# Will this change to a Trainium2 kernel pass its check?

The kernel runs 3 model parts in a row (whispd, granmoe, helium) on the 8 cores of one Trainium2 chip. It is written with Tile and Bass and kept as a source tree under src/, which a build step joins into one file. The check builds it, runs it in the instruction-level simulator with the race detector on, and compares the outputs with a reference. The source before the change passes.

## The change

~~~diff
--- a/src/common/consts.py
+++ b/src/common/consts.py
@@ -1,9 +1,8 @@
 from src.common.kinds import ADD, FREE, GE, NE
 from src.common.order import wait
 HIDDEN = -float(2**100)
-def emit(k):
-    t, pool, dve = k.t, k.pool, k.dve
-    p, d = k.sem("consts.pool"), k.sem("consts.dve")
+def identity(k):
+    t, dve, d = k.t, k.dve, k.sem("consts.dve")
     dve.memset(t.ident[:], 0.0)
     dve.memset(t.mask[:, 0:192], 0.0)
     dve.memset(t.mask[:, 192:288], HIDDEN)
@@ -14,14 +13,18 @@
     dve.memset(t.ones[:], 1.0).then_inc(d, 1)
     dve.memset(t.values[:, :, :, 64], 1.0)
     dve.memset(t.values_c[:, 0:6, 64:208], 1.0).then_inc(d, 1)
-    wait(k, pool, ("consts.dve", 1))
-    for step, (out, op, sign, n) in enumerate(((t.ident[:], NE, 1, 128), (t.mask[:, 96:192], GE, 1, 96), (t.mask_t[:, 1, :], GE, -1, 96))):
-        wait(k, pool, ("consts.pool", step))
-        fill = 1.0 if op == NE else HIDDEN
-        pool.affine_select(out=out, in_=out, compare_op=op, fill=fill, base=0, pattern=[[-sign, n]], channel_multiplier=sign).then_inc(p, 1)
-    for step, out in enumerate((t.keys[64:65], t.keys_c[64:65]), 3):
-        wait(k, pool, ("consts.pool", step))
-        pool.memset(out, 1.0).then_inc(p, 1)
+    wait(k, k.pool, ("consts.dve", 1))
+    _select(k, t.ident[:], NE, 1, 128)
+def masks(k):
+    for step, (out, sign) in enumerate(((k.t.mask[:, 96:192], 1), (k.t.mask_t[:, 1, :], -1)), 1):
+        wait(k, k.pool, ("consts.pool", step))
+        _select(k, out, GE, sign, 96)
+def _select(k, out, op, sign, n):
+    fill = 1.0 if op == NE else HIDDEN
+    k.pool.affine_select(out=out, in_=out, compare_op=op, fill=fill, base=0, pattern=[[-sign, n]], channel_multiplier=sign).then_inc(k.sem("consts.pool"), 1)
+def row(k, keys, step):
+    wait(k, k.pool, ("consts.pool", step))
+    k.pool.memset(keys[64:65], 1.0).then_inc(k.sem("consts.pool"), 1)
 def emit_folds(k):
     t, dve, d = k.t, k.dve, k.sem("consts.dve")
     with k.nc.allow_low_precision(reason="sums of one 1 and zeros"):
--- a/src/schedule.py
+++ b/src/schedule.py
@@ -19,62 +19,84 @@
     helium(k, index)
     settle(k)
 def enter(k, every):
-    vectors.fetch(k, k.sp, "kv", loads.group(k, "kv"))
     stream.issue(k, every)
     tables.logs(k)
     k.locate()
-    consts.emit(k)
+    consts.identity(k)
+    for name in ("kv", "gain", "qkv"):
+        vectors.fetch(k, k.pool, name, loads.group(k, name))
+    consts.masks(k)
     exchange.meet(k)
-    for name in ("gain", "qkv", "cross", "mlp"):
-        vectors.fetch(k, k.pool, name, loads.group(k, name))
-    vectors.fetch(k, k.pool, "granmoe", granmoe_loads.vectors(k))
-    vectors.fetch(k, k.pool, "helium", helium_loads.vectors(k))
+    consts.row(k, k.t.keys, 3)
+    vectors.fetch(k, k.pool, "cross", loads.group(k, "cross"))
 def whispd(k, index):
+    self_attention(k, index)
+    cross_attention(k, index)
+    feed_forward(k, index)
+def self_attention(k, index):
     t = k.t
-    k.pe.wait_ge(k.sem("consts.pool"), 1)
-    wait(k, k.pe, ("vec.kv", 32), ("consts.dve", 2))
+    wait(k, k.pe, ("consts.pool", 1), ("consts.dve", 2))
     norms.statistics(k, index)
-    biases.emit(k, 0)
     norms.normalize(k)
     cross_kv.turned(k, 0, index)
     cross_kv.lifted(k, 0)
-    for i in range(4):
-        cross_kv.turned(k, i + 1, index)
-        cross_kv.lifted(k, i + 1)
-        cross_kv.product_keys(k, i, index)
+    wait(k, k.pe, ("vec.kv", 32))
+    biases.emit(k, 0)
+    qkv.seed(k)
+    biases.emit(k, 1)
+    for n in (0, 1):
+        biases.copied(k, n)
+    norms.first_gains(k)
+    cross_kv.product_keys(k, 0, index)
+    cross_kv.keys_copied(k, 0)
+    norms.turn_in(k)
+    cross_kv.product_values(k, 0, index)
+    cross_kv.values_copied(k, 0)
+    qkv.queries(k, index)
+    qkv.keys(k, index)
+    cross_kv.turned(k, 1, index)
+    cross_kv.lifted(k, 1)
+    self_attn.scores(k)
+    self_attn.maxima(k)
+    qkv.values(k, index)
+    self_attn.rows(k)
+    self_attn.shift(k)
+    cross_kv.product_keys(k, 1, index)
+    self_attn.mix(k)
+    cross_kv.turned(k, 2, index)
+    cross_kv.lifted(k, 2)
+    self_attn.turned(k)
+    cross_kv.keys_copied(k, 1)
+    out_proj.gather(k, "heads", t.mix_t, t.mix_all, ("self.dve", 7))
+    vectors.fetch(k, k.pool, "mlp", loads.group(k, "mlp"))
+    source_tiles(k, index)
+    out_proj.project(k, "heads", index, "wo", 2, t.mix_all)
+def source_tiles(k, index):
+    for i in range(1, 5):
         cross_kv.product_values(k, i, index)
-        cross_kv.copies(k, i)
-        if i == 2:
-            norms.turn_in(k)
+        cross_kv.values_copied(k, i)
         if i == 3:
-            wait(k, k.pe, ("vec.qkv", 48), ("ln_a.hi", 3))
-            qkv.seed(k)
-            biases.emit(k, 1)
-    cross_kv.piece(k, 0)
-    qkv.emit(k, index)
-    self_attn.scores(k)
-    cross_kv.product_keys(k, 4, index)
-    self_attn.maxima(k)
-    self_attn.shift(k)
-    cross_kv.product_values(k, 4, index)
-    self_attn.mix(k)
-    cross_kv.turned(k, 5, index)
-    self_attn.turned(k)
-    out_proj.gather(k, "heads", t.mix_t, t.mix_all, ("self.dve", 7))
-    cross_kv.lifted(k, 5)
-    cross_kv.copies(k, 4)
+            cross_kv.piece(k, 0)
+            consts.row(k, k.t.keys_c, 4)
+            out_proj.seed_x(k, index)
+            cross_q.seed(k)
+        if i < 4:
+            cross_kv.product_keys(k, i + 1, index)
+            cross_kv.keys_copied(k, i + 1)
+            cross_kv.turned(k, i + 2, index)
+            cross_kv.lifted(k, i + 2)
+    norms.other_gains(k)
+def cross_attention(k, index):
+    t = k.t
     cross_kv.product_keys(k, 5, index)
     cross_kv.product_values(k, 5, index)
-    cross_kv.copies(k, 5)
+    warm.spin(k, 8, bank=3)
+    norms.before_cross(k)
+    cross_kv.keys_copied(k, 5)
+    cross_kv.values_copied(k, 5)
     cross_kv.piece(k, 1)
-    out_proj.seed_x(k, index)
-    norms.other_gains(k)
-    granmoe_tokens.gain(k)
-    cache.rotation(k)
-    cross_q.seed(k)
-    out_proj.project(k, "heads", index, "wo", 2, t.mix_all)
-    warm.spin(k, NORM, bank=3)
-    norms.before_cross(k)
+    vectors.fetch(k, k.pool, "granmoe", granmoe_loads.vectors(k))
+    vectors.fetch(k, k.pool, "helium", helium_loads.vectors(k))
     cross_q.emit(k, index)
     out_proj.seed_bias(k)
     cross_attn.emit(k)
@@ -82,9 +104,12 @@
     out_proj.gather(k, "heads2", t.mix_t2, t.mix_all2, ("cross.mix_t", 1))
     mlp.seed(k)
     warm.spin(k, 18, bank=3)
+    granmoe_tokens.gain(k)
     fold.expert(k, 0, index)
     consts.emit_folds(k)
+    cache.rotation(k)
     out_proj.project(k, "heads2", index, "wco", 6, t.mix_all2)
+def feed_forward(k, index):
     warm.spin(k, NORM, bank=3)
     norms.before_mlp(k)
     tables.gelu(k)
--- a/src/whispd/biases.py
+++ b/src/whispd/biases.py
@@ -3,12 +3,14 @@
 from src.common.order import wait
 from src.whispd.config import B_CK, B_CV, B_K, B_V, E
 def emit(k, n):
-    t, bank, ones = k.t, k.ps[(5, 3)[n]], k.t.ones
+    t, bank, ones = k.t, k.ps[(1, 6)[n]], k.t.ones
     first_k, first_v = ((B_CK, B_CV), (B_K, B_V))[n]
     for h in range(3):
         at = E if h == 1 else 0
         row(k.pe, bank[at : at + E, 192 + h : 193 + h], t.rows[0:1, first_k + h * E : first_k + h * E + E], ones[0:1, 0:1], opens=h < 2)
     row(k.pe, bank[:, 0:192], ones[0:1, 0:128], t.rows[0:1, first_v : first_v + 192], opens=True).then_inc(k.sem("bias.pe"), 1)
+def copied(k, n):
+    t, bank = k.t, k.ps[(1, 6)[n]]
     wait(k, k.dve, ("bias.pe", n + 1))
     k.dve.tensor_copy(out=t.k_bias[0:E, n, 0:3:2], in_=bank[0:E, 192:195:2]).then_inc(k.sem("bias.dve"), 1)
     k.dve.tensor_copy(out=t.k_bias[E : 2 * E, n, 1:2], in_=bank[E : 2 * E, 193:194]).then_inc(k.sem("bias.dve"), 1)
--- a/src/whispd/cross_attn.py
+++ b/src/whispd/cross_attn.py
@@ -7,27 +7,28 @@
 from src.whispd.config import E, HEADS, ROWS, SCALE, TILES, WIDE
 from src.whispd.cross_kv import values
 ROUNDS = 3
+ORDER = ((0, 0), (0, 1), (1, 0), (1, 1), (0, 2), (1, 2), (2, 0), (2, 1), (2, 2))
 RING = 2
 SHIFTED = (5, 7)
-def scores(k, r):
-    t, (h, j) = k.t, divmod(r, ROUNDS)
-    bank = k.ps[2 + r % RING]
-    if r == 0:
-        wait(k, k.pe, ("cq.act", 2))
-    if r in (1, 2):
-        exchange.landed(k, k.pe, f"kv.in{r - 1}", 2 * exchange.EACH)
-    if r >= RING:
-        before, step = divmod(r - RING, ROUNDS)
-        wait(k, k.pe, ("cross.max", 4 * before + step + 1))
+def scores(k, n):
+    t, (h, j) = k.t, ORDER[n]
+    bank = k.ps[2 + n % RING]
+    if n < ORDER.index((0, j)) + 1:
+        wait(k, k.pe, *(((("cq.act", 2), ("kv.keys", 8)), (("kv.keys", 12),), ())[j]))
+        if j:
+            exchange.landed(k, k.pe, f"kv.in{j - 1}", 2 * exchange.EACH)
+    if n >= RING:
+        wait(k, k.pe, ("cross.max", n - RING + 1))
     chain(k.pe, bank[0:ROWS, :].rearrange("q (i r) -> q i r", i=4), [(t.queries_c[0:E, h, :], t.keys_c[0:E, 4 * j : 4 * j + 4, h, :])], opens=True).then_inc(k.sem("cross.s"), 1)
-    k.dve.wait_ge(k.sem("cross.s"), r + 1)
-    softmax.negated_max(k.dve, t.neg9[:, r : r + 1], bank[0:ROWS, :]).then_inc(k.sem("cross.max"), 1)
+    k.dve.wait_ge(k.sem("cross.s"), n + 1)
+    at = ROUNDS * h + j
+    softmax.negated_max(k.dve, t.neg9[:, at : at + 1], bank[0:ROWS, :]).then_inc(k.sem("cross.max"), 1)
     if j == ROUNDS - 1:
-        k.dve.wait_ge(k.sem("cross.max"), 4 * h + 3)
-        k.dve.tensor_reduce(out=t.neg[:, h : h + 1], in_=t.neg9[:, 3 * h : 3 * h + 3], axis=FREE, op=mybir.AluOpType.min).then_inc(k.sem("cross.max"), 1)
+        k.dve.wait_ge(k.sem("cross.max"), n + 1)
+        k.dve.tensor_reduce(out=t.neg[:, h : h + 1], in_=t.neg9[:, 3 * h : 3 * h + 3], axis=FREE, op=mybir.AluOpType.min).then_inc(k.sem("cross.min"), 1)
 def max_row(k, h):
     t = k.t
-    wait(k, k.pe, ("cross.max", 4 * h + 4), ("cross.row", h))
+    wait(k, k.pe, ("cross.min", h + 1), ("cross.row", h))
     src = k.ps[4][E : E + 1, h * 96 : h * 96 + 96]
     softmax.max_row(k.pe, src, t.neg[:, h : h + 1], t.ident).then_inc(k.sem("cross.r"), 1)
 def row_copy(k, h):
@@ -36,7 +37,7 @@
 def shifted(k, h, j):
     t, u = k.t, ROUNDS * h + j
     bank = k.ps[SHIFTED[u % 2]]
-    wait(k, k.pe, ("cross.exp", u - 1) if u >= 2 else ("kv.mem_t", 6))
+    wait(k, k.pe, ("cross.exp", u - 1) if u >= 2 else ("kv.vals", 6))
     wait(k, k.pe, ("cross.row", h + 1))
     for i in range(4):
         last = k.pe.matmul(bank[:, i * 96 : i * 96 + 96], lhsT=t.keys_c[:, 4 * j + i, h, :], rhs=t.queries_c[:, h, :], start=i == 0, stop=True, skip_group_check=True)
@@ -53,33 +54,26 @@
     if h == HEADS - 1:
         last.then_inc(k.sem("cross.pv"), 1)
 def emit(k):
-    wait(k, k.pe, ("kv.keys", 12), ("kv.vals", 6))
-    scores(k, 0)
-    scores(k, 1)
-    scores(k, 2)
-    scores(k, 3)
+    for n in range(7):
+        scores(k, n)
     max_row(k, 0)
     row_copy(k, 0)
-    scores(k, 4)
     shifted(k, 0, 0)
-    scores(k, 5)
-    shifted(k, 0, 1)
-    shifted(k, 0, 2)
-    scores(k, 6)
+    scores(k, 7)
     max_row(k, 1)
     row_copy(k, 1)
-    scores(k, 7)
+    shifted(k, 0, 1)
+    scores(k, 8)
+    shifted(k, 0, 2)
     shifted(k, 1, 0)
-    scores(k, 8)
     mix(k, 0)
     shifted(k, 1, 1)
     shifted(k, 1, 2)
     max_row(k, 2)
     row_copy(k, 2)
     mix(k, 1)
-    shifted(k, 2, 0)
-    shifted(k, 2, 1)
-    shifted(k, 2, 2)
+    for j in range(ROUNDS):
+        shifted(k, 2, j)
     mix(k, 2)
 def finish(k):
     t = k.t
--- a/src/whispd/cross_kv.py
+++ b/src/whispd/cross_kv.py
@@ -8,6 +8,7 @@
 from src.whispd.qkv import pair_and_third
 OWN = 6
 PIECES = ((0, 4), (4, 6))
+VALUES = (0, 1, 2, 3, 2, 7)
 def values(t, i):
     return t.values_c[:, i, 0 : HEADS * WIDE].rearrange("p (h e) -> p h e", h=HEADS)
 def turned(k, i, index):
@@ -23,7 +24,8 @@
     t, ps, mem_t = k.t, k.ps[5 + i % 2], k.t.mem_t[:, i % 2]
     if i == 0:
         need(k, k.pe, index, "wck.0")
-        wait(k, k.pe, ("bias.dve", 3))
+    if i == 1:
+        wait(k, k.pe, ("bias.dve", 6))
     wait(k, k.pe, ("kv.keys", max(2 * i - 2, 0)), ("kv.mem_t", i + 1))
     for n, (out, cols) in enumerate(pair_and_third(ps, 128)):
         last = chain(k.pe, out, [(t.wck[:, c, cols], mem_t[:, c, :]) for c in range(6)], opens=n == 0)
@@ -33,14 +35,14 @@
     if i == 0:
         need(k, k.pe, index, "wcv.0")
     wait(k, k.pe, ("kv.vals", max(i - 1, 0)))
-    chain(k.pe, k.ps[i % 2][:, 0:192], [(mem_t[:, c, :], t.wcv[:, c, :]) for c in range(6)], opens=True).then_inc(k.sem("kv.pv"), 1)
-def copies(k, i):
-    t = k.t
-    wait(k, k.dve, ("kv.pk", i + 1))
-    biases.keys_out(k, t.keys_c[0:E, i], k.ps[5 + i % 2], 0, 128, k.sem("kv.keys"))
+    chain(k.pe, k.ps[VALUES[i]][:, 0:192], [(mem_t[:, c, :], t.wcv[:, c, :]) for c in range(6)], opens=True).then_inc(k.sem("kv.pv"), 1)
+def keys_copied(k, i):
+    wait(k, k.dve, ("kv.pk", i + 1), ("bias.dve", 3))
+    biases.keys_out(k, k.t.keys_c[0:E, i], k.ps[5 + i % 2], 0, 128, k.sem("kv.keys"))
+def values_copied(k, i):
     wait(k, k.act, ("kv.pv", i + 1))
-    by_head = k.ps[i % 2][:, 0:192].rearrange("r (h e) -> r h e", h=HEADS)
-    k.act.copy(out=values(t, i)[:, :, 0:E], in_=by_head).then_inc(k.sem("kv.vals"), 1)
+    by_head = k.ps[VALUES[i]][:, 0:192].rearrange("r (h e) -> r h e", h=HEADS)
+    k.act.copy(out=values(k.t, i)[:, :, 0:E], in_=by_head).then_inc(k.sem("kv.vals"), 1)
 def piece(k, n):
     t, (lo, hi) = k.t, PIECES[n]
     wait(k, k.pool, ("kv.keys", 2 * hi), ("kv.vals", hi))
--- a/src/whispd/loads.py
+++ b/src/whispd/loads.py
@@ -31,10 +31,10 @@
         mem[0],
         *_rows(k, "wck", "w_ck"),
         *_rows(k, "wcv", "w_cv"),
-        *mem[1:],
         *_rows(k, "wq", "w_q"),
         *_rows(k, "wk", "w_k"),
         *_rows(k, "wv", "w_v"),
+        *mem[1:],
         *_rows(k, "wo", "w_o", 2),
         *_rows(k, "wcq", "w_cq"),
         *_rows(k, "wco", "w_co", 6, trickle=True),
--- a/src/whispd/norms.py
+++ b/src/whispd/norms.py
@@ -12,10 +12,12 @@
     prenorm.statistics(k, "ln_a", _tiles(k))
 def normalize(k):
     prenorm.normalize(k, "ln_a", _tiles(k))
-def turn_in(k):
+def first_gains(k):
     t = k.t
     k.dve.wait_ge(k.sem("vec.gain"), 32)
     k.dve.tensor_copy(out=t.gains[:, 0:12], in_=t.gains_in[:, 0:12]).then_inc(k.sem("gains.dve"), 1)
+def turn_in(k):
+    t = k.t
     k.dve.wait_ge(k.sem("gains.dve"), 1)
     k.act.wait_ge(k.sem("gains.dve"), 1)
     ready = [[("ln_a.dve", 8 + 2 * i), ("consts.pool", 1)] for i in range(2)]
--- a/src/whispd/out_proj.py
+++ b/src/whispd/out_proj.py
@@ -7,7 +7,7 @@
 HALVES = ((0, 0, 512), (1, 512, 768))
 def seed_x(k, index):
     need(k, k.pe, index, "x")
-    wait(k, k.pe, ("vec.cross", 64), ("kv.vals", 6))
+    wait(k, k.pe, ("vec.cross", 64), ("self.dve", 6), ("kv.vals", 2))
     x = k.t.x[:].rearrange("q p d -> q (p d)")
     for bank, lo, hi in HALVES:
         out = k.ps[bank][0:ROWS, 0 : hi - lo]
--- a/src/whispd/qkv.py
+++ b/src/whispd/qkv.py
@@ -10,30 +10,31 @@
     wait(k, k.pe, ("vec.qkv", 48), ("consts.dve", 2))
     for i, (out, cols) in enumerate(pair_and_third(k.ps[4], 192)):
         row(k.pe, out, k.t.rows[0:1, B_Q + cols.start : B_Q + cols.stop], k.t.ones[0:1, 0:192], opens=i == 0)
-def emit(k, index):
-    t, ps, pe = k.t, k.ps, k.pe
-    done = k.sem("qkv.pe")
-    wait(k, pe, ("ln_a.lo", 3), ("ln_a.hi", 3))
-    for bank, name in ((4, "wq"), (2, "wk")):
-        need(k, pe, index, name + ".0")
-        for i, (out, cols) in enumerate(pair_and_third(ps[bank], 192)):
-            last = chain(pe, out, [(getattr(t, name)[:, c, cols], t.h_t[:, c, :]) for c in range(6)], opens=bank == 2 and i == 0)
-        last.then_inc(done, 1)
-    need(k, pe, index, "wv.0")
-    wait(k, pe, ("bias.dve", 6))
-    for j in range(2):
-        last = chain(pe, ps[3][0:ROWS, j * 192 : j * 192 + 192], [(t.h_t[:, c, j * 96 : j * 96 + 96], t.wv[:, c, :]) for c in range(6)], opens=j == 0)
-    last.then_inc(done, 1)
-    copies(k)
-def copies(k):
-    t, ps, act, dve = k.t, k.ps, k.sem("qkv.act"), k.sem("qkv.dve")
+def _products(k, index, bank, name, opens):
+    t, pe = k.t, k.pe
+    need(k, pe, index, name + ".0")
+    for i, (out, cols) in enumerate(pair_and_third(k.ps[bank], 192)):
+        last = chain(pe, out, [(getattr(t, name)[:, c, cols], t.h_t[:, c, :]) for c in range(6)], opens=opens and i == 0)
+    last.then_inc(k.sem("qkv.pe"), 1)
+def queries(k, index):
+    t, act, bank = k.t, k.sem("qkv.act"), k.ps[4]
+    wait(k, k.pe, ("ln_a.lo", 3), ("ln_a.hi", 3))
+    _products(k, index, 4, "wq", False)
     k.act.wait_ge(k.sem("qkv.pe"), 1)
     mine = ds(k.at.act_rows, 96)
-    both = ps[4][0:E, 0:384].rearrange("e (h q) -> e h q", h=2)
+    both = bank[0:E, 0:384].rearrange("e (h q) -> e h q", h=2)
     k.act.copy(out=t.queries[0:E, 0:3:2, :], in_=both[:, :, mine]).then_inc(act, 1)
-    k.act.copy(out=t.queries[0:E, 1, :], in_=ps[4][E : 2 * E, mine]).then_inc(act, 1)
+    k.act.copy(out=t.queries[0:E, 1, :], in_=bank[E : 2 * E, mine]).then_inc(act, 1)
+def keys(k, index):
+    _products(k, index, 2, "wk", True)
     wait(k, k.dve, ("qkv.pe", 2), ("bias.dve", 6))
-    biases.keys_out(k, t.keys[0:E], ps[2], 1, 192, dve)
+    biases.keys_out(k, k.t.keys[0:E], k.ps[2], 1, 192, k.sem("qkv.dve"))
+def values(k, index):
+    t, pe, bank = k.t, k.pe, k.ps[3]
+    need(k, pe, index, "wv.0")
+    for j in range(2):
+        last = chain(pe, bank[0:ROWS, j * 192 : j * 192 + 192], [(t.h_t[:, c, j * 96 : j * 96 + 96], t.wv[:, c, :]) for c in range(6)], opens=j == 0)
+    last.then_inc(k.sem("qkv.pe"), 1)
     k.act.wait_ge(k.sem("qkv.pe"), 3)
-    k.act.copy(out=t.values[:, :, :, 0:E], in_=ps[3][0:ROWS, 0:384].rearrange("r (j h e) -> r j h e", j=2, h=3)).then_inc(act, 1)
+    k.act.copy(out=t.values[:, :, :, 0:E], in_=bank[0:ROWS, 0:384].rearrange("r (j h e) -> r j h e", j=2, h=3)).then_inc(k.sem("qkv.act"), 1)
 
--- a/src/whispd/self_attn.py
+++ b/src/whispd/self_attn.py
@@ -8,7 +8,7 @@
 def scores(k):
     t, ps, pe = k.t, k.ps, k.pe
     ident = t.ident[0:ROWS, 0:ROWS]
-    wait(k, pe, ("consts.pool", 5), ("qkv.act", 2), ("qkv.dve", 2))
+    wait(k, pe, ("consts.pool", 4), ("qkv.act", 2), ("qkv.dve", 2))
     for bank, heads in ((4, (0, 1)), (2, (2,))):
         n = len(heads)
         wide = t.mask[:, ds(k.at.pe_mask, 192)].rearrange("q (o r) -> q o r", o=1).broadcast_to([ROWS, n, 192])
@@ -17,18 +17,21 @@
             last = chain(pe, ps[bank][0:ROWS, i * 192 : i * 192 + 192], [(t.queries[0:E, h, :], t.keys[0:E, h, :])])
         last.then_inc(k.sem("self.pe"), 1)
 def maxima(k):
-    t, ps, pe = k.t, k.ps, k.pe
+    t, ps = k.t, k.ps
     done, dve = k.sem("self.pe"), k.sem("self.dve")
     k.dve.wait_ge(done, 1)
     softmax.negated_max(k.dve, t.neg[:, 0:2], ps[4][0:ROWS, 0:384].rearrange("q (h r) -> q h r", h=2)).then_inc(dve, 1)
     k.dve.wait_ge(done, 2)
     softmax.negated_max(k.dve, t.neg[:, 2:3], ps[2][0:ROWS, 0:192]).then_inc(dve, 1)
-    wait(k, pe, ("qkv.act", 3), ("self.dve", 2))
+def rows(k):
+    t, ps, pe = k.t, k.ps, k.pe
+    done = k.sem("self.pe")
+    wait(k, pe, ("kv.vals", 1), ("self.dve", 2))
     for h in range(HEADS):
-        last = softmax.max_row(pe, ps[3][E : E + 1, h * 96 : h * 96 + 96], t.neg[:, h : h + 1], t.ident)
+        last = softmax.max_row(pe, ps[0][E : E + 1, h * 96 : h * 96 + 96], t.neg[:, h : h + 1], t.ident)
     last.then_inc(done, 1)
     k.act.wait_ge(done, 3)
-    k.act.copy(out=t.queries[E : E + 1], in_=ps[3][E : E + 1, 0:288].rearrange("e (h q) -> e h q", h=3)).then_inc(k.sem("self.act"), 1)
+    k.act.copy(out=t.queries[E : E + 1], in_=ps[0][E : E + 1, 0:288].rearrange("e (h q) -> e h q", h=3)).then_inc(k.sem("self.act"), 1)
 def shift(k):
     t, ps, pe = k.t, k.ps, k.pe
     done = k.sem("self.pe")
@@ -46,14 +49,14 @@
 def mix(k):
     t, ps, pe = k.t, k.ps, k.pe
     done = k.sem("self.pe")
-    wait(k, pe, ("consts.dve", 3))
+    wait(k, pe, ("consts.dve", 3), ("qkv.act", 3))
     for j in range(2):
         wait(k, pe, ("self.act", 2 + j))
         for h in range(HEADS):
-            last = chain(pe, ps[3][0:ROWS, h * WIDE : h * WIDE + WIDE], [(t.probs[:, j, h * 96 : h * 96 + 96], t.values[:, j, h, :])], opens=j == 0 and h == 0)
+            last = chain(pe, ps[0][0:ROWS, h * WIDE : h * WIDE + WIDE], [(t.probs[:, j, h * 96 : h * 96 + 96], t.values[:, j, h, :])], opens=j == 0 and h == 0)
     last.then_inc(done, 1)
     k.dve.wait_ge(done, 6)
-    mixed = ps[3][0:ROWS, 0 : HEADS * WIDE].rearrange("q (h e) -> q h e", h=HEADS)
+    mixed = ps[0][0:ROWS, 0 : HEADS * WIDE].rearrange("q (h e) -> q h e", h=HEADS)
     softmax.divide(k.dve, t.mixed[:].rearrange("q (h e) -> q h e", h=HEADS), mixed, t.inverse[:], k.sem("self.dve"), 2, t.v_bias[0:ROWS, 1, :])
 def turned(k):
     t, done = k.t, k.sem("self.pe")
~~~

## Review

No result has been printed yet; the diff reorders the whispd phase and moves banks and vector loads. Which steps does the old src/schedule.py run, and in which order?

~~~text
$ cat -n src/schedule.py | sed -n '1,80p'
1	from src.common import consts, exchange, stream, tables, vectors, warm
2	from src.common.order import wait
3	from src.granmoe import combine, experts, fold
4	from src.granmoe import loads as granmoe_loads
5	from src.granmoe import tokens as granmoe_tokens
6	from src.helium import attend, cache, output
7	from src.helium import loads as helium_loads
8	from src.helium import qkv as helium_qkv
9	from src.helium import tokens as helium_tokens
10	from src.whispd import biases, cross_attn, cross_kv, cross_q, handover, loads, mlp, norms, out_proj, qkv, self_attn
11	NORM = 18
12	def emit(k):
13	    early, late = granmoe_loads.weights(k)
14	    every = loads.weights(k) + early + helium_loads.caches(k) + late + helium_loads.weights(k)
15	    index = {load.name: i for i, load in enumerate(every)}
16	    enter(k, every)
17	    whispd(k, index)
18	    granmoe(k, index)
19	    helium(k, index)
20	    settle(k)
21	def enter(k, every):
22	    vectors.fetch(k, k.sp, "kv", loads.group(k, "kv"))
23	    stream.issue(k, every)
24	    tables.logs(k)
25	    k.locate()
26	    consts.emit(k)
27	    exchange.meet(k)
28	    for name in ("gain", "qkv", "cross", "mlp"):
29	        vectors.fetch(k, k.pool, name, loads.group(k, name))
30	    vectors.fetch(k, k.pool, "granmoe", granmoe_loads.vectors(k))
31	    vectors.fetch(k, k.pool, "helium", helium_loads.vectors(k))
32	def whispd(k, index):
33	    t = k.t
34	    k.pe.wait_ge(k.sem("consts.pool"), 1)
35	    wait(k, k.pe, ("vec.kv", 32), ("consts.dve", 2))
36	    norms.statistics(k, index)
37	    biases.emit(k, 0)
38	    norms.normalize(k)
39	    cross_kv.turned(k, 0, index)
40	    cross_kv.lifted(k, 0)
41	    for i in range(4):
42	        cross_kv.turned(k, i + 1, index)
43	        cross_kv.lifted(k, i + 1)
44	        cross_kv.product_keys(k, i, index)
45	        cross_kv.product_values(k, i, index)
46	        cross_kv.copies(k, i)
47	        if i == 2:
48	            norms.turn_in(k)
49	        if i == 3:
50	            wait(k, k.pe, ("vec.qkv", 48), ("ln_a.hi", 3))
51	            qkv.seed(k)
52	            biases.emit(k, 1)
53	    cross_kv.piece(k, 0)
54	    qkv.emit(k, index)
55	    self_attn.scores(k)
56	    cross_kv.product_keys(k, 4, index)
57	    self_attn.maxima(k)
58	    self_attn.shift(k)
59	    cross_kv.product_values(k, 4, index)
60	    self_attn.mix(k)
61	    cross_kv.turned(k, 5, index)
62	    self_attn.turned(k)
63	    out_proj.gather(k, "heads", t.mix_t, t.mix_all, ("self.dve", 7))
64	    cross_kv.lifted(k, 5)
65	    cross_kv.copies(k, 4)
66	    cross_kv.product_keys(k, 5, index)
67	    cross_kv.product_values(k, 5, index)
68	    cross_kv.copies(k, 5)
69	    cross_kv.piece(k, 1)
70	    out_proj.seed_x(k, index)
71	    norms.other_gains(k)
72	    granmoe_tokens.gain(k)
73	    cache.rotation(k)
74	    cross_q.seed(k)
75	    out_proj.project(k, "heads", index, "wo", 2, t.mix_all)
76	    warm.spin(k, NORM, bank=3)
77	    norms.before_cross(k)
78	    cross_q.emit(k, index)
79	    out_proj.seed_bias(k)
80	    cross_attn.emit(k)
~~~

The old order is printed; self_attn.scores stands at line 55, the values product of tile 4 at line 59 before self_attn.mix at line 60, and that of tile 5 at line 67. Which PSUM banks and waits does src/whispd/cross_kv.py use for turned, lifted, the products and the pieces?

~~~text
$ cat -n src/whispd/cross_kv.py | sed -n '1,70p'
1	from src.common import exchange
2	from src.common.matmul import chain
3	from src.common.order import wait
4	from src.common.stream import need
5	from src.common.transpose import turn
6	from src.whispd import biases
7	from src.whispd.config import E, HEADS, WIDE
8	from src.whispd.qkv import pair_and_third
9	OWN = 6
10	PIECES = ((0, 4), (4, 6))
11	def values(t, i):
12	    return t.values_c[:, i, 0 : HEADS * WIDE].rearrange("p (h e) -> p h e", h=HEADS)
13	def turned(k, i, index):
14	    t = k.t
15	    need(k, k.pe, index, f"mem.{(0, 1, 1, 3, 3, 3)[i]}")
16	    wait(k, k.pe, ("kv.mem_t", i))
17	    turn(k.pe, [(k.pb[7][:, c * 128 : c * 128 + 128], t.mem[:, i, c:768:6]) for c in range(6)], t.ident).then_inc(k.sem("kv.turned"), 1)
18	def lifted(k, i):
19	    t = k.t
20	    wait(k, k.act, ("kv.turned", i + 1), ("kv.pv", max(i - 1, 0)))
21	    k.act.copy(out=t.mem_t[:, i % 2], in_=k.pb[7][:, 0:768].rearrange("p (c r) -> p c r", c=6)).then_inc(k.sem("kv.mem_t"), 1)
22	def product_keys(k, i, index):
23	    t, ps, mem_t = k.t, k.ps[5 + i % 2], k.t.mem_t[:, i % 2]
24	    if i == 0:
25	        need(k, k.pe, index, "wck.0")
26	        wait(k, k.pe, ("bias.dve", 3))
27	    wait(k, k.pe, ("kv.keys", max(2 * i - 2, 0)), ("kv.mem_t", i + 1))
28	    for n, (out, cols) in enumerate(pair_and_third(ps, 128)):
29	        last = chain(k.pe, out, [(t.wck[:, c, cols], mem_t[:, c, :]) for c in range(6)], opens=n == 0)
30	    last.then_inc(k.sem("kv.pk"), 1)
31	def product_values(k, i, index):
32	    t, mem_t = k.t, k.t.mem_t[:, i % 2]
33	    if i == 0:
34	        need(k, k.pe, index, "wcv.0")
35	    wait(k, k.pe, ("kv.vals", max(i - 1, 0)))
36	    chain(k.pe, k.ps[i % 2][:, 0:192], [(mem_t[:, c, :], t.wcv[:, c, :]) for c in range(6)], opens=True).then_inc(k.sem("kv.pv"), 1)
37	def copies(k, i):
38	    t = k.t
39	    wait(k, k.dve, ("kv.pk", i + 1))
40	    biases.keys_out(k, t.keys_c[0:E, i], k.ps[5 + i % 2], 0, 128, k.sem("kv.keys"))
41	    wait(k, k.act, ("kv.pv", i + 1))
42	    by_head = k.ps[i % 2][:, 0:192].rearrange("r (h e) -> r h e", h=HEADS)
43	    k.act.copy(out=values(t, i)[:, :, 0:E], in_=by_head).then_inc(k.sem("kv.vals"), 1)
44	def piece(k, n):
45	    t, (lo, hi) = k.t, PIECES[n]
46	    wait(k, k.pool, ("kv.keys", 2 * hi), ("kv.vals", hi))
47	    flat = lambda ap: ap.rearrange("p i h e -> p (i h e)")
48	    exchange.across_halves(k, f"kv.in{n}", [
49	        (flat(t.keys_c[0:E, OWN + lo : OWN + hi]), flat(t.keys_c[0:E, lo:hi])),
50	        tuple(t.values_c[:, a + lo : a + hi].rearrange("p i w -> p (i w)") for a in (OWN, 0)),
51	    ])
~~~

Which banks, semaphores and waits does src/whispd/self_attn.py hold in all its steps, including the shift and turned functions that the diff leaves alone?

~~~text
$ cat -n src/whispd/self_attn.py | sed -n '1,80p'
1	from src.common import softmax
2	from src.common.kinds import ds
3	from src.common.matmul import chain
4	from src.common.order import wait
5	from src.common.transpose import turn
6	from src.whispd.config import E, HEADS, ROWS, SCALE, WIDE
7	SHIFTED = (4, 2)
8	def scores(k):
9	    t, ps, pe = k.t, k.ps, k.pe
10	    ident = t.ident[0:ROWS, 0:ROWS]
11	    wait(k, pe, ("consts.pool", 5), ("qkv.act", 2), ("qkv.dve", 2))
12	    for bank, heads in ((4, (0, 1)), (2, (2,))):
13	        n = len(heads)
14	        wide = t.mask[:, ds(k.at.pe_mask, 192)].rearrange("q (o r) -> q o r", o=1).broadcast_to([ROWS, n, 192])
15	        chain(pe, ps[bank][0:ROWS, 0 : n * 192].rearrange("q (h r) -> q h r", h=n), [(ident, wide)], opens=True)
16	        for i, h in enumerate(heads):
17	            last = chain(pe, ps[bank][0:ROWS, i * 192 : i * 192 + 192], [(t.queries[0:E, h, :], t.keys[0:E, h, :])])
18	        last.then_inc(k.sem("self.pe"), 1)
19	def maxima(k):
20	    t, ps, pe = k.t, k.ps, k.pe
21	    done, dve = k.sem("self.pe"), k.sem("self.dve")
22	    k.dve.wait_ge(done, 1)
23	    softmax.negated_max(k.dve, t.neg[:, 0:2], ps[4][0:ROWS, 0:384].rearrange("q (h r) -> q h r", h=2)).then_inc(dve, 1)
24	    k.dve.wait_ge(done, 2)
25	    softmax.negated_max(k.dve, t.neg[:, 2:3], ps[2][0:ROWS, 0:192]).then_inc(dve, 1)
26	    wait(k, pe, ("qkv.act", 3), ("self.dve", 2))
27	    for h in range(HEADS):
28	        last = softmax.max_row(pe, ps[3][E : E + 1, h * 96 : h * 96 + 96], t.neg[:, h : h + 1], t.ident)
29	    last.then_inc(done, 1)
30	    k.act.wait_ge(done, 3)
31	    k.act.copy(out=t.queries[E : E + 1], in_=ps[3][E : E + 1, 0:288].rearrange("e (h q) -> e h q", h=3)).then_inc(k.sem("self.act"), 1)
32	def shift(k):
33	    t, ps, pe = k.t, k.ps, k.pe
34	    done = k.sem("self.pe")
35	    strip = t.mask_t[:].rearrange("r j q -> r (j q)")
36	    for j, bank in enumerate(SHIFTED):
37	        hidden = strip[:, ds(k.at.pe_mask + 96 * j, 96)].rearrange("r (o q) -> r o q", o=1).broadcast_to([ROWS, HEADS, 96])
38	        chain(pe, ps[bank][0:ROWS, 0:288].rearrange("r (h q) -> r h q", h=3), [(t.ident[0:ROWS, 0:ROWS], hidden)], opens=True)
39	    wait(k, pe, ("self.act", 1))
40	    for j, bank in enumerate(SHIFTED):
41	        for h in range(HEADS):
42	            last = chain(pe, ps[bank][0:ROWS, h * 96 : h * 96 + 96], [(t.keys[:, h, j * 96 : j * 96 + 96], t.queries[:, h, :])])
43	        last.then_inc(done, 1)
44	        k.act.wait_ge(done, 4 + j)
45	        softmax.weights(k.act, t.probs[:, j, :], ps[bank][0:ROWS, 0:288], SCALE).then_inc(k.sem("self.act"), 1)
46	def mix(k):
47	    t, ps, pe = k.t, k.ps, k.pe
48	    done = k.sem("self.pe")
49	    wait(k, pe, ("consts.dve", 3))
50	    for j in range(2):
51	        wait(k, pe, ("self.act", 2 + j))
52	        for h in range(HEADS):
53	            last = chain(pe, ps[3][0:ROWS, h * WIDE : h * WIDE + WIDE], [(t.probs[:, j, h * 96 : h * 96 + 96], t.values[:, j, h, :])], opens=j == 0 and h == 0)
54	    last.then_inc(done, 1)
55	    k.dve.wait_ge(done, 6)
56	    mixed = ps[3][0:ROWS, 0 : HEADS * WIDE].rearrange("q (h e) -> q h e", h=HEADS)
57	    softmax.divide(k.dve, t.mixed[:].rearrange("q (h e) -> q h e", h=HEADS), mixed, t.inverse[:], k.sem("self.dve"), 2, t.v_bias[0:ROWS, 1, :])
58	def turned(k):
59	    t, done = k.t, k.sem("self.pe")
60	    wait(k, k.pe, ("self.dve", 6))
61	    turn(k.pe, [(k.pb[4][0:32, j * 96 : j * 96 + 96], t.mixed[:, j:192:6]) for j in range(6)], t.ident).then_inc(done, 1)
62	    k.dve.wait_ge(done, 7)
63	    k.dve.tensor_copy(out=t.mix_t[:], in_=k.pb[4][0:32, 0:576]).then_inc(k.sem("self.dve"), 1)
~~~

The hazards are banks 0, 1, 2, 3, 6 and 7 shared by new users, t.keys_c row 64 after the lost consts.pool count 5, and the vector loads. Which lines in src/ wait on consts.pool or use the keys_c tile?

~~~text
$ grep -rnE 'consts\.pool|keys_c|consts\.dve' src
src/schedule.py:34:    k.pe.wait_ge(k.sem("consts.pool"), 1)
src/schedule.py:35:    wait(k, k.pe, ("vec.kv", 32), ("consts.dve", 2))
src/common/consts.py:6:    p, d = k.sem("consts.pool"), k.sem("consts.dve")
src/common/consts.py:17:    wait(k, pool, ("consts.dve", 1))
src/common/consts.py:19:        wait(k, pool, ("consts.pool", step))
src/common/consts.py:22:    for step, out in enumerate((t.keys[64:65], t.keys_c[64:65]), 3):
src/common/consts.py:23:        wait(k, pool, ("consts.pool", step))
src/common/consts.py:26:    t, dve, d = k.t, k.dve, k.sem("consts.dve")
src/whispd/cross_attn.py:22:    chain(k.pe, bank[0:ROWS, :].rearrange("q (i r) -> q i r", i=4), [(t.queries_c[0:E, h, :], t.keys_c[0:E, 4 * j : 4 * j + 4, h, :])], opens=True).then_inc(k.sem("cross.s"), 1)
src/whispd/cross_attn.py:42:        last = k.pe.matmul(bank[:, i * 96 : i * 96 + 96], lhsT=t.keys_c[:, 4 * j + i, h, :], rhs=t.queries_c[:, h, :], start=i == 0, stop=True, skip_group_check=True)
src/whispd/cross_kv.py:40:    biases.keys_out(k, t.keys_c[0:E, i], k.ps[5 + i % 2], 0, 128, k.sem("kv.keys"))
src/whispd/cross_kv.py:49:        (flat(t.keys_c[0:E, OWN + lo : OWN + hi]), flat(t.keys_c[0:E, lo:hi])),
src/whispd/handover.py:25:    wait(k, k.pe, ("consts.dve", 7))
src/whispd/plan.py:43:    ("keys_c", [65, 12, 3, 128], BF16),
src/whispd/plan.py:54:OVER_KEYS, _ = lay("state", AT["keys_c"], [
src/whispd/plan.py:58:OWN, OVER_END = lay("state", AT["keys_c"] + 7680, [("own", [24, 768], BF16)])
src/whispd/self_attn.py:11:    wait(k, pe, ("consts.pool", 5), ("qkv.act", 2), ("qkv.dve", 2))
src/whispd/self_attn.py:49:    wait(k, pe, ("consts.dve", 3))
src/whispd/qkv.py:10:    wait(k, k.pe, ("vec.qkv", 48), ("consts.dve", 2))
src/whispd/norms.py:21:    ready = [[("ln_a.dve", 8 + 2 * i), ("consts.pool", 1)] for i in range(2)]
src/granmoe/plan.py:21:assert LOW_END <= before.AT["keys_c"]
src/granmoe/plan.py:22:HIGH, HIGH_END = lay("state", before.AT["keys_c"], [
src/granmoe/plan.py:27:assert HIGH_END <= before.AT["keys_c"] + 7680
src/helium/plan.py:47:assert LOW_END <= whispd.AT["keys_c"]
~~~

src/whispd/cross_kv.py imports exchange and sends its pieces with across_halves. Which core increments the kv.in semaphores, and does the landing of a piece order the receiving core's own Pool instructions?

~~~text
$ cat -n src/common/exchange.py | sed -n '1,80p'
1	from src.common import routes
2	LANDED = 16
3	EACH = 8
4	WITHIN = 4 * EACH
5	ROOT = 0
6	def meet(k):
7	    k.pool.remote_sem_update_broadcast(k.sem("meet"), k.sem("meet.left"), replica_group_size=8)
8	def gather(k, name, out, src, pattern, **sizes):
9	    return k.pool.remote_dma_broadcast_einops(out, src, k.sem(name), k.sem(name + ".left"), repeat=pattern, sizes=sizes or None)
10	def scatter(k, name, out, src, pattern, **sizes):
11	    return k.pool.remote_dma_broadcast_einops(out, src, k.sem(name), k.sem(name + ".left"), rearrange=pattern, sizes=sizes or None)
12	def within_half(k, name, out_src):
13	    for arm, rank in routes.arms(k):
14	        for member in range(4):
15	            to = rank // 4 * 4 + member
16	            routes.send(k, arm, to, routes.engines(rank, to), *out_src(rank % 4, member), name)
17	def across_halves(k, name, moves):
18	    for arm, rank in routes.arms(k):
19	        for out, src in moves:
20	            routes.send(k, arm, rank ^ 4, routes.engines(rank, rank ^ 4), out, src, name)
21	def to_all(k, name, out_src_of_rank):
22	    for arm, rank in routes.arms(k):
23	        if move := out_src_of_rank(rank):
24	            for to in sorted(range(8), key=lambda to: to // 4 == rank // 4):
25	                routes.send(k, arm, to, routes.engines(rank, to), *move, name)
26	def to_root(k, name, out_src_of_rank):
27	    for arm, rank in routes.arms(k):
28	        if move := out_src_of_rank(rank):
29	            routes.send(k, arm, ROOT, routes.engines(rank, ROOT), *move, name)
30	def landed(k, engine, name, count=LANDED):
31	    engine.wait_ge(k.sem(name), count)
32	def left(k, engine, *sends):
33	    for name, count in sends:
34	        engine.wait_ge(k.sem(name + ".left"), count)
35	def at_root(k, *arrivals):
36	    for _, rank in routes.arms(k):
37	        if rank == ROOT:
38	            for name, count in arrivals:
39	                landed(k, k.pool, name, count)
40	def left_by_some(k, name, count, ranks):
41	    for _, rank in routes.arms(k):
42	        if rank in ranks:
43	            left(k, k.pool, (name, count))
44	def blank_elsewhere(k, *tensors):
45	    for _, rank in routes.arms(k):
46	        for i, tensor in enumerate(tensors if rank != ROOT else ()):
47	            k.pool.wait_ge(k.sem("blank"), i)
48	            k.pool.memset(tensor[:], 0.0).then_inc(k.sem("blank"), 1)
49	            k.pool.wait_ge(k.sem("blank"), i + 1)
~~~

The grep showed keys_c read at lines 22 and 42 of src/whispd/cross_attn.py. Which waits stand before cross shifted and mix, and where is keys_c row 64 first read?

~~~text
$ cat -n src/whispd/cross_attn.py | sed -n '1,80p'
1	from concourse import mybir
2	from src.common import exchange, softmax
3	from src.common.kinds import FREE
4	from src.common.matmul import chain
5	from src.common.order import wait
6	from src.common.transpose import turn
7	from src.whispd.config import E, HEADS, ROWS, SCALE, TILES, WIDE
8	from src.whispd.cross_kv import values
9	ROUNDS = 3
10	RING = 2
11	SHIFTED = (5, 7)
12	def scores(k, r):
13	    t, (h, j) = k.t, divmod(r, ROUNDS)
14	    bank = k.ps[2 + r % RING]
15	    if r == 0:
16	        wait(k, k.pe, ("cq.act", 2))
17	    if r in (1, 2):
18	        exchange.landed(k, k.pe, f"kv.in{r - 1}", 2 * exchange.EACH)
19	    if r >= RING:
20	        before, step = divmod(r - RING, ROUNDS)
21	        wait(k, k.pe, ("cross.max", 4 * before + step + 1))
22	    chain(k.pe, bank[0:ROWS, :].rearrange("q (i r) -> q i r", i=4), [(t.queries_c[0:E, h, :], t.keys_c[0:E, 4 * j : 4 * j + 4, h, :])], opens=True).then_inc(k.sem("cross.s"), 1)
23	    k.dve.wait_ge(k.sem("cross.s"), r + 1)
24	    softmax.negated_max(k.dve, t.neg9[:, r : r + 1], bank[0:ROWS, :]).then_inc(k.sem("cross.max"), 1)
25	    if j == ROUNDS - 1:
26	        k.dve.wait_ge(k.sem("cross.max"), 4 * h + 3)
27	        k.dve.tensor_reduce(out=t.neg[:, h : h + 1], in_=t.neg9[:, 3 * h : 3 * h + 3], axis=FREE, op=mybir.AluOpType.min).then_inc(k.sem("cross.max"), 1)
28	def max_row(k, h):
29	    t = k.t
30	    wait(k, k.pe, ("cross.max", 4 * h + 4), ("cross.row", h))
31	    src = k.ps[4][E : E + 1, h * 96 : h * 96 + 96]
32	    softmax.max_row(k.pe, src, t.neg[:, h : h + 1], t.ident).then_inc(k.sem("cross.r"), 1)
33	def row_copy(k, h):
34	    k.act.wait_ge(k.sem("cross.r"), h + 1)
35	    k.act.copy(out=k.t.queries_c[E : E + 1, h, :], in_=k.ps[4][E : E + 1, h * 96 : h * 96 + 96]).then_inc(k.sem("cross.row"), 1)
36	def shifted(k, h, j):
37	    t, u = k.t, ROUNDS * h + j
38	    bank = k.ps[SHIFTED[u % 2]]
39	    wait(k, k.pe, ("cross.exp", u - 1) if u >= 2 else ("kv.mem_t", 6))
40	    wait(k, k.pe, ("cross.row", h + 1))
41	    for i in range(4):
42	        last = k.pe.matmul(bank[:, i * 96 : i * 96 + 96], lhsT=t.keys_c[:, 4 * j + i, h, :], rhs=t.queries_c[:, h, :], start=i == 0, stop=True, skip_group_check=True)
43	    last.then_inc(k.sem("cross.st"), 1)
44	    k.act.wait_ge(k.sem("cross.st"), u + 1)
45	    out = t.probs_c[:, h, 4 * j : 4 * j + 4, :]
46	    softmax.weights(k.act, out, bank[:, 0:384].rearrange("r (i q) -> r i q", i=4), SCALE).then_inc(k.sem("cross.exp"), 1)
47	def mix(k, h):
48	    t = k.t
49	    for i in range(TILES):
50	        if i % 4 == 0:
51	            wait(k, k.pe, ("cross.exp", ROUNDS * h + i // 4 + 1))
52	        last = chain(k.pe, k.ps[6][0:ROWS, h * WIDE : h * WIDE + WIDE], [(t.probs_c[:, h, i, :], values(t, i)[:, h, :])], opens=h == 0 and i == 0)
53	    if h == HEADS - 1:
54	        last.then_inc(k.sem("cross.pv"), 1)
55	def emit(k):
56	    wait(k, k.pe, ("kv.keys", 12), ("kv.vals", 6))
57	    scores(k, 0)
58	    scores(k, 1)
59	    scores(k, 2)
60	    scores(k, 3)
61	    max_row(k, 0)
62	    row_copy(k, 0)
63	    scores(k, 4)
64	    shifted(k, 0, 0)
65	    scores(k, 5)
66	    shifted(k, 0, 1)
67	    shifted(k, 0, 2)
68	    scores(k, 6)
69	    max_row(k, 1)
70	    row_copy(k, 1)
71	    scores(k, 7)
72	    shifted(k, 1, 0)
73	    scores(k, 8)
74	    mix(k, 0)
75	    shifted(k, 1, 1)
76	    shifted(k, 1, 2)
77	    max_row(k, 2)
78	    row_copy(k, 2)
79	    mix(k, 1)
80	    shifted(k, 2, 0)
~~~

The new order moves cross_q.seed, and the self-attention turn uses bank 4. Which bank does the seed in src/whispd/cross_q.py take, and which wait orders it after the DVE copy that raises self.dve to 7?

~~~text
$ cat -n src/whispd/cross_q.py | sed -n '1,40p'
1	from src.common.matmul import chain, row
2	from src.common.order import wait
3	from src.common.prenorm import ORDER, ready
4	from src.common.stream import need
5	from src.whispd.config import B_CQ, E
6	from src.whispd.qkv import pair_and_third
7	def seed(k):
8	    wait(k, k.pe, ("vec.cross", 64), ("self.dve", 7))
9	    for i, (out, cols) in enumerate(pair_and_third(k.ps[4], 96)):
10	        row(k.pe, out, k.t.rows[0:1, B_CQ + cols.start : B_CQ + cols.stop], k.t.ones[0:1, 0:96], opens=i == 0)
11	def emit(k, index):
12	    t, ps = k.t, k.ps[4]
13	    need(k, k.pe, index, "wcq.0")
14	    for out, cols in pair_and_third(ps, 96):
15	        for c in ORDER:
16	            if cols.start == 0:
17	                ready(k, k.pe, "ln_c", c)
18	            last = chain(k.pe, out, [(t.wcq[:, c, cols], t.h_t[:, c, 0:96])])
19	    last.then_inc(k.sem("cq.pe"), 1)
20	    k.act.wait_ge(k.sem("cq.pe"), 1)
21	    k.act.copy(out=t.queries_c[0:E, 0:3:2, :], in_=ps[0:E, 0:192].rearrange("e (h q) -> e h q", h=2)).then_inc(k.sem("cq.act"), 1)
22	    k.act.copy(out=t.queries_c[0:E, 1, :], in_=ps[E : 2 * E, 0:96]).then_inc(k.sem("cq.act"), 1)
~~~

The new code waits for consts.pool 4 at most on PE while row(keys_c) raises it to 5. Which lines wait for a vec semaphore, and could one of them stand on PE between the keys_c memset and cross shifted?

~~~text
$ grep -rnE 'vec\.' src
src/schedule.py:35:    wait(k, k.pe, ("vec.kv", 32), ("consts.dve", 2))
src/schedule.py:50:            wait(k, k.pe, ("vec.qkv", 48), ("ln_a.hi", 3))
src/common/vectors.py:3:        engine.dma_start(out=out, in_=src).then_inc(k.sem(f"vec.{group}"), 16)
src/whispd/cross_q.py:8:    wait(k, k.pe, ("vec.cross", 64), ("self.dve", 7))
src/whispd/out_proj.py:10:    wait(k, k.pe, ("vec.cross", 64), ("kv.vals", 6))
src/whispd/out_proj.py:17:    wait(k, k.pe, ("vec.mlp", 80), ("ln_c.dve", 5), ("ln_c.act", 3))
src/whispd/qkv.py:10:    wait(k, k.pe, ("vec.qkv", 48), ("consts.dve", 2))
src/whispd/norms.py:17:    k.dve.wait_ge(k.sem("vec.gain"), 32)
src/whispd/norms.py:24:    wait(k, k.dve, ("vec.cross", 64), ("vec.mlp", 80))
src/granmoe/tokens.py:11:    wait(k, k.dve, ("vec.granmoe", 64))
src/helium/cache.py:15:    wait(k, dve, ("vec.helium", 80))
~~~

The schedule runs exchange.meet on Pool. Which lines in src/ wait on meet?

~~~text
$ grep -rnE 'meet|def wait|engine\.wait_ge|barrier|semaphore|def locate' src
src/schedule.py:27:    exchange.meet(k)
src/schedule.py:128:    exchange.landed(k, k.pool, "meet")
src/schedule.py:130:    sent = {"meet": 16, "heads": within, "kv.in0": 16, "kv.in1": 16, "heads2": within, "slices": within, "x2_in": 16, "x2": 16, "y1_in": 16, "mix_h": 16, "y1": 8}
src/common/stream.py:8:    engine.wait_ge(slot(k, i), 16 * (i // RING + 1))
src/common/order.py:1:def wait(k, engine, *conditions):
src/common/order.py:3:        engine.wait_ge(k.sem(name), count)
src/common/exchange.py:6:def meet(k):
src/common/exchange.py:7:    k.pool.remote_sem_update_broadcast(k.sem("meet"), k.sem("meet.left"), replica_group_size=8)
src/common/exchange.py:31:    engine.wait_ge(k.sem(name), count)
src/common/exchange.py:34:        engine.wait_ge(k.sem(name + ".left"), count)
src/common/context.py:13:            self._sems[name] = self.tc.alloc_semaphore(name, fresh=True)
src/common/context.py:15:    def locate(self):
src/common/prenorm.py:58:    engine.wait_ge(k.sem(name + (".lo" if c < 3 else ".hi")), c % 3 + 1)
~~~

meet is waited for on Pool in settle. With consts.pool 5 left without a PE waiter, where in lib/concourse is the race detector?

~~~text
$ grep -rnE 'race_detect|RaceDetect|race detector|happens.before|vector_clock' lib/concourse
(library or docs, not printed)
~~~

The grep of src/ showed that src/common/context.py allocates semaphores from tc at line 13. Are the tiles plain placed memory there, or does Tile add dependencies of its own between the Pool memset and the PE reads?

~~~text
$ cat -n src/common/context.py | sed -n '1,60p'
1	from types import SimpleNamespace
2	from src.common import arena
3	class Context:
4	    def __init__(self, tc, ins, psum, placings):
5	        nc = self.nc = tc.nc
6	        self.tc, self.ins = tc, ins
7	        self.pe, self.act, self.dve, self.pool, self.sp = nc.tensor, nc.scalar, nc.vector, nc.gpsimd, nc.sync
8	        self.t = arena.place(nc, placings)
9	        self.ps, self.pb = arena.banks(psum)
10	        self._sems = {}
11	    def sem(self, name):
12	        if name not in self._sems:
13	            self._sems[name] = self.tc.alloc_semaphore(name, fresh=True)
14	        return self._sems[name]
15	    def locate(self):
16	        pe, act = self.pe.partition_id(), self.act.partition_id()
17	        self.at = SimpleNamespace(
18	            act_rows=self.act.snap(act // 4 * 96),
19	            pe_half=self.pe.snap(pe // 4 * 768),
20	            pe_mask=self.pe.snap(96 - pe // 4 * 96),
21	            pe_column=self.pe.snap(pe % 4 * 256),
22	        )
~~~

src/common/context.py places tiles as plain memory with hand-made semaphores. The race detector's class starts at line 112 of lib/concourse/race_detector.pyi. What do lines 112 to 190 say of the order between two engines and of clocks received from another core?

~~~text
$ cat -n lib/concourse/race_detector.pyi | sed -n '112,190p'
(library or docs, not printed)
~~~

Those lines showed engine clocks with updates and remote arrivals, and no rule that lets simulated time order accesses. An open hazard is keys_c row 64: PE waits stop at consts.pool 4 while its memset raises 5. Does the check report that as a race?

## Verdict

1. The change reorders whispd, moves PSUM banks and splits the constants. row(keys_c) now follows piece(0) on Pool and raises consts.pool from 4 to 5.
2. Before, src/whispd/self_attn.py line 11 made PE wait for consts.pool 5, which covered t.keys[64:65] and t.keys_c[64:65]. Now that wait is 4, which covers keys only. The other PE waits are 1. No wait for 5 is left in src/.
3. Cross shifted, line 42 of src/whispd/cross_attn.py, reads all 65 partitions of keys_c on PE. Its waits are cross.row, kv.vals 6 or cross.exp. scores reads 0:E and adds kv.keys 12, kv.in0 and kv.in1. ACT raises the first group, and DVE raises kv.keys. The kv.in counts come from rank xor 4, whose Pool clock does not hold this core's memset. The heads gather and the mlp fetch stand before the memset; no granmoe or helium vector wait precedes the reads. Nothing orders write and read.
4. Banks: values 2 in bank 2 follows self.act 3; values 3 in bank 3 follows qkv.act 3; bank 4 has self.dve 7; bank 7 has kv.mem_t 6, then kv.vals 6. These are closed.
5. cross.max counts one to nine in ORDER, and cross.min follows. No cycle was found.
6. Still open, weighed low: the bodies of biases.keys_out and softmax.divide were not read. The unordered keys_c row weighs most: data race, likely on every core.

Forecast: data race.

## The check

~~~text
tile_stack_whispd_granmoe_helium.py: 46 modules, 1605 lines
E   concourse.bass_interp.WorkerRaceCondition: Worker process crashed during simulation: 1 (exit code 1), 2 (exit code 1), 3 (exit code 1), 4 (exit code 1), 5 (exit code 1), 6 (exit code 1), 7 (exit code 1)
E   Worker 1 raised bass_rust.RaceCondition: Single-core race (core 0)
E   WRITE(timed_kernel/k_cache_185) without proper synchronization with prior op READ(timed_kernel/wck_108) which is PE instruction #232, but this WRITE is only synchronized with PE instructions through #230. The current op is SDMA packets on HWDGE queue of SP (qSPDynamicHW) engines 0,1,2,3,4,5,6,7,8,9,10,11,12,13,14,15 (#33 on engine 0).
E   Prior Instruction I-4958 :  PE Matmult out=[dt.float32@banks_set+3072:[[4096, 128], [1, 128]]] in=[dt.bfloat16@timed_kernel/mem_t_140_set+896:[[1536, 128], [1, 128]], dt.bfloat16@timed_kernel/wck_108_set+192:[[1152, 128], [1, 128]]] start_tensor_calc=False stop_tensor_calc=False tile_size=(128, 128) tile_position=(0, 0)  layer=timed_kernel
E   Current Instruction I-295 :  SP DMACopy wait:S[stream.1]>=64 out=[dt.bfloat16@timed_kernel/k_cache_185_set:[[3072, 128], [128, 8], [1, 128]]] in=[dt.bfloat16@helium_k_past_set:[[128, 128], [16384, 8], [1, 128]]] queue=qSPDynamicHW mode=Copy oob_is_err=True cce_op=AluOpType.bypass single_packet=False ant_dge_precooked=True  update:S[stream.1]+=16 layer=timed_kernel
E   Prior READ AP: PhysicalAccessPattern(ap=[[1152, 128], [1, 128]], offset=192, dtype=dt.bfloat16, dynamic_ap_info=None, memref='timed_kernel/wck_108', memsetref='timed_kernel/wck_108_set', shape_register=None, bass_ap=None)
E   Current WRITE AP: PhysicalAccessPattern(ap=[[3072, 128], [128, 8], [1, 128]], offset=0, dtype=dt.bfloat16, dynamic_ap_info=None, memref='timed_kernel/k_cache_185', memsetref='timed_kernel/k_cache_185_set', shape_register=None, bass_ap=None)
E   Shadow view of prior READ:105
E   Shadow view of current WRITE:512
E   Prior Instruction Traceback:
E     File "test_sim_stack_whispd_granmoe_helium.py", line 1161, in test_tile_stack_whispd_granmoe_helium
E       _rtest()
E     File "test_sim_stack_whispd_granmoe_helium.py", line 867, in test_tile_stack_whispd_granmoe_helium
E       _ret = tile_stack_whispd_granmoe_helium_kernel(tc, ins, outs)
E     File "src/main.py:19, in tile_stack_whispd_granmoe_helium_kernel
E       schedule__emit(k)
E     File "src/schedule.py:17, in schedule__emit
E       schedule__whispd(k, index)
E     File "src/schedule.py:34, in schedule__whispd
E       schedule__cross_attention(k, index)
E     File "src/schedule.py:91, in schedule__cross_attention
E       whispd_cross_kv__product_keys(k, 5, index)
E     File "src/whispd/cross_kv.py:31, in whispd_cross_kv__product_keys
E       last = common_matmul__chain(k.pe, out, [(t.wck[:, c, cols], mem_t[:, c, :]) for c in range(6)], opens=n == 0)
E     File "src/common/matmul.py:4, in common_matmul__chain
E       last = pe.matmul(out, lhsT=lhs_t, rhs=rhs, start=opens and i == 0, stop=i == len(pairs) - 1, skip_group_check=True)
E   Current Instruction Traceback:
E     File "test_sim_stack_whispd_granmoe_helium.py", line 1161, in test_tile_stack_whispd_granmoe_helium
E       _rtest()
E     File "test_sim_stack_whispd_granmoe_helium.py", line 867, in test_tile_stack_whispd_granmoe_helium
E       _ret = tile_stack_whispd_granmoe_helium_kernel(tc, ins, outs)
E     File "src/main.py:19, in tile_stack_whispd_granmoe_helium_kernel
E       schedule__emit(k)
E     File "src/schedule.py:16, in schedule__emit
E       schedule__enter(k, every)
E     File "src/schedule.py:22, in schedule__enter
E       common_stream__issue(k, every)
E     File "src/common/stream.py:18, in common_stream__issue
E       k.sp.dma_start(out=load.dst, in_=load.src).then_inc(common_stream__slot(k, i), 16)
E   caused by RuntimeError: in instruction I-295: OpDebugInfo(OpDebugInfoData { op_name: None, tensorizer_id: None, filename: Some("tile_stack_whispd_granmoe_helium.py"), lineno: Some(200), bass_funcname: Some("common_stream__issue"), kernel_name: Some("test_tile_stack_whispd_granmoe_helium:timed_kernel"), 
E   (The other workers' errors are in this exception's `raised`, and on stderr.)
1 failed
~~~

## Finding the cause

The check reports a data race, but the printed one is k_cache over wck, not the keys_c row that the verdict weighed most. READ_OUT at line 2 of src/helium/loads.py waits for heads.pe 2. Which loads carry it, at which tiles?

~~~text
$ cat -n src/helium/loads.py | sed -n '1,40p'
1	from src.common.stream import Load
2	READ_OUT = (("heads.pe", 2),)
3	READ_OUT2 = (("cq.pe", 1), ("heads2.pe", 2))
4	def vectors(k):
5	    t = k.t
6	    rows = [(t.hel_gain_in[:].rearrange("p (h c) -> p h c", h=2), k.ins["helium_g_a"].rearrange("(h p c) -> p h c", h=2, c=8))]
7	    for out, name in ((t.cos_in, "cos"), (t.sin_in, "sin")):
8	        src = k.ins["helium_" + name].rearrange("o i -> i o")
9	        rows += [(out[odd:128:2, :], src) for odd in (0, 1)]
10	    return rows
11	def caches(k):
12	    out = []
13	    for name in ("k", "v"):
14	        src, dst = k.ins[f"helium_{name}_past"].rearrange("b o s e -> s (b o) e"), getattr(k.t, name + "_cache")
15	        out += [Load(f"{name}_cache.{n}", dst[:, 8 * n : 8 * n + 8, :], src[:, 8 * n : 8 * n + 8, :], READ_OUT, True) for n in range(3)]
16	    return out
17	def weights(k):
18	    t, out = k.t, []
19	    for name in ("q", "k", "v"):
20	        src = k.ins["helium_w_" + name].rearrange("(h p c) n -> p h c n", h=2, c=8)
21	        dst = getattr(t, f"w{name}_h")[:].rearrange("p (h c) n -> p h c n", h=2)
22	        out.append(Load(f"w{name}_h", dst, src, READ_OUT))
23	    after = (*READ_OUT2, ("x2", 16))
24	    out.append(Load("woh", t.woh[:], k.ins["helium_w_o"].rearrange("(j p) n -> p j n", p=128), after))
25	    return out
~~~

The error names k_cache overlapping wck. Where does src/helium/plan.py place k_cache and the other helium tiles?

~~~text
$ cat -n src/helium/plan.py | sed -n '1,60p'
1	from src.common.arena import lay
2	from src.common.kinds import BF16, F32
3	from src.granmoe import plan as before
4	from src.whispd import plan as whispd
5	STREAM, _ = lay("stream", 0, [
6	    ("wq_h", [128, 16, 256], BF16),
7	    ("wk_h", [128, 16, 128], BF16),
8	    ("wv_h", [128, 16, 128], BF16),
9	    ("k_cache", [128, 24, 128], BF16),
10	    ("v_cache", [128, 24, 128], BF16),
11	    ("woh", [128, 16, 256], BF16),
12	    ("keys_t", [128, 24, 130], BF16),
13	    ("q_sparse", [128, 1560], BF16),
14	    ("x2_in", [24, 1024], BF16),
15	    ("x2", [24, 1024], BF16),
16	    ("mix_ht", [128, 2, 24], BF16),
17	    ("mix_hall", [128, 16, 24], BF16),
18	    ("y_t", [128, 2, 24], BF16),
19	    ("y_own", [24, 256], BF16),
20	    ("y2", [24, 8, 256], BF16),
21	])
22	CONSTS, _ = lay("consts", before.CONSTS_END, [
23	    ("hel_gain_in", [128, 16], BF16),
24	    ("hel_gain", [128, 16], F32),
25	    ("cos_in", [128, 1], BF16),
26	    ("sin_in", [128, 1], BF16),
27	    ("turn_by", [128, 4], F32),
28	    ("turned_cos", [128, 128], BF16),
29	    ("turn_all", [128, 128], BF16),
30	])
31	LOW, LOW_END = lay("state", before.LOW_END, [
32	    ("h_h", [128, 16, 24], BF16),
33	    ("squares", [128, 192], BF16),
34	    ("hel_rstd", [128, 24], F32),
35	    ("qk_t", [128, 72], BF16),
36	    ("v_t", [128, 24], BF16),
37	    ("v_new", [24, 128], BF16),
38	    ("hel_max", [64, 1], F32),
39	    ("hel_sum", [64, 1], F32),
40	    ("weights", [64, 129], F32),
41	    ("shares", [64, 129], BF16),
42	    ("shares_t", [128, 24, 2], BF16),
43	    ("newest", [64, 24], BF16),
44	    ("newest_t", [24, 24, 2], BF16),
45	    ("ones_all", [128, 128], BF16),
46	])
47	assert LOW_END <= whispd.AT["keys_c"]
48	PLACES = STREAM + CONSTS + LOW
~~~

The error names only the helium load. Which granmoe loads come in the stream before it, with which gates?

~~~text
$ cat -n src/granmoe/loads.py | sed -n '1,45p'
1	from src.common.exchange import WITHIN
2	from src.common.stream import Load
3	from src.granmoe.config import BLOCKS, EXPERTS
4	from src.whispd.handover import ARRIVED
5	def vectors(k):
6	    gain = k.ins["granmoe_g_m"]
7	    rows = [(k.t.moe_gain_in[:, s : s + n], gain[f : f + 128 * n].rearrange("(p c) -> p c", c=n)) for s, f, n in BLOCKS]
8	    return rows + [(k.t.gates[:], k.ins["granmoe_gates"][:, :])]
9	GATES = {(1, "wd"): [("heads2", WITHIN), ("heads2.left", WITHIN)], (2, "wu"): [("y0", ARRIVED)]}
10	TRICKLE = ((1, "wg"), (1, "wu"))
11	def block(e, matrix, slot):
12	    return slot // 2 * 2 if (e, matrix) in TRICKLE else (0, 0, 2, 2, 2, 2, 6, 6)[slot]
13	def weights(k):
14	    out = []
15	    for e in range(EXPERTS):
16	        for short, name in (("wg", "gate"), ("wu", "up")):
17	            src, dst, trickle = k.ins["granmoe_w_" + name], getattr(k.t, f"{short}{e}"), (e, short) in TRICKLE
18	            for s, f, n in BLOCKS:
19	                rows, step = src[e, f : f + 128 * n, :].rearrange("(p c) n -> p c n", c=n), 2 if trickle else n
20	                for c in range(0, n, step):
21	                    after = GATES.get((e, short), ()) if s + c == 0 else ()
22	                    out.append(Load(f"{short}{e}.{s + c}", dst[:, s + c : s + c + step, :], rows[:, c : c + step, :], after, trickle))
23	        rows = k.ins["granmoe_w_down"][e].rearrange("(p c) n -> p c n", c=4)
24	        out.append(Load(f"wd{e}", getattr(k.t, f"wd{e}")[:], rows, GATES.get((e, "wd"), ())))
25	    first = next(i for i, load in enumerate(out) if load.name.startswith("wg1"))
26	    return out[:first], out[first:]
~~~

The printed error shows worker 1. Which other workers in check.log report a race?

~~~text
$ grep -rnE 'without proper synchronization|Race' check.log
33:bass_rust.RaceCondition: Single-core race (core 3)
97:bass_rust.RaceCondition: Single-core race (core 2)
161:bass_rust.RaceCondition: Single-core race (core 0)
225:bass_rust.RaceCondition: Single-core race (core 4)
289:bass_rust.RaceCondition: Single-core race (core 1)
353:bass_rust.RaceCondition: Single-core race (core 5)
417:bass_rust.RaceCondition: Single-core race (core 6)
481:E   concourse.bass_interp.WorkerRaceCondition: Worker process crashed during simulation: 1 (exit code 1), 2 (exit code 1), 3 (exit code 1), 4 (exit code 1), 5 (exit code 1), 6 (exit code 1), 7 (exit code 1)
482:E   Worker 1 raised bass_rust.RaceCondition: Single-core race (core 0)
483:E   WRITE(timed_kernel/k_cache_185) without proper synchronization with prior op READ(timed_kernel/wck_108) which is PE instruction #232, but this WRITE is only synchronized with PE instructions through #230. The current op is SDMA packets on HWDGE queue of SP (qSPDynamicHW) engines 0,1,2,3,4,5,6,7,8,9,10,11,12,13,
~~~

Placement of stream tiles starts at offset 0 in whispd. How does src/granmoe/plan.py lay its stream weights, and do they overlap wck or wcv?

~~~text
$ cat -n src/granmoe/plan.py | sed -n '1,50p'
1	from src.common.arena import lay
2	from src.common.kinds import BF16, F32
3	from src.whispd import plan as before
4	EXPERTS, _ = lay("experts", 0, [(f"{n}{e}", [128, 4, 1024] if n == "wd" else [128, 8, 512], BF16) for e in range(4) for n in ("wg", "wu", "wd")])
5	CONSTS, CONSTS_END = lay("consts", before.CONSTS_END, [
6	    ("moe_gain_in", [128, 8], BF16),
7	    ("moe_gain", [128, 8], F32),
8	    ("gates", [128, 4], BF16),
9	    ("gated", [128, 4], F32),
10	    ("moe_squares", [128, 2], F32),
11	    ("moe_sum", [128, 1], F32),
12	    ("moe_rstd", [128, 1], F32),
13	])
14	LOW, LOW_END = lay("state", 0, [
15	    ("h_m", [128, 6, 128], BF16),
16	    ("eighth", [128, 1024], BF16),
17	    ("silu", [128, 2, 512], F32),
18	    ("hidden", [128, 2, 512], BF16),
19	    ("scratch", [128, 768], BF16),
20	])
21	assert LOW_END <= before.AT["keys_c"]
22	HIGH, HIGH_END = lay("state", before.AT["keys_c"], [
23	    ("hidden_t", [128, 2, 4, 128], BF16),
24	    ("part_m", [128, 1024], BF16),
25	    ("y1_own", [16, 1024], BF16),
26	])
27	assert HIGH_END <= before.AT["keys_c"] + 7680
28	FAR, FAR_END = lay("state", before.AT["values_c"], [
29	    ("y1_in", [128, 1024], BF16),
30	    ("y1", [128, 1024], BF16),
31	    ("x2_own", [3, 1024], BF16),
32	])
33	assert FAR_END <= before.AT["mem_t"] + 1536
34	FOLD, _ = lay("state", before.STATE_END, [("repeat", [128, 2, 512], BF16)])
35	PLACES = EXPERTS + CONSTS + LOW + HIGH + FAR + FOLD
~~~

src/granmoe/plan.py puts the experts in their own region, and its gates do not touch wck. check.log shows k_cache over wck on core 0. Do waits for kv.pv 6 and consts.pool 5 clear the reports?

Two orders were lost. First, src/helium/plan.py puts k_cache at stream offset 16384 (8192 + 4096 + 4096), up to 22528. In src/whispd/plan.py wck starts at 16128 (3 x 2304 + 9216), ends at 18432, and wcv ends at 20736. READ_OUT, line 2 of src/helium/loads.py, waits only for heads.pe 2. The diff puts project ahead of product_keys and product_values of tile 5, so that count no longer covers their reads. Second, the diff moved the keys_c row 64 behind piece 0 and cut the self-attention wait from consts.pool 5 to 4, and no PE wait for 5 was put before cross shifted.

~~~diff
--- a/src/helium/loads.py
+++ b/src/helium/loads.py
@@ -1,5 +1,5 @@
 from src.common.stream import Load
-READ_OUT = (("heads.pe", 2),)
+READ_OUT = (("heads.pe", 2), ("kv.pv", 6))
 READ_OUT2 = (("cq.pe", 1), ("heads2.pe", 2))
 def vectors(k):
     t = k.t
--- a/src/whispd/cross_attn.py
+++ b/src/whispd/cross_attn.py
@@ -56,6 +56,7 @@
 def emit(k):
     for n in range(7):
         scores(k, n)
+    wait(k, k.pe, ("consts.pool", 5))
     max_row(k, 0)
     row_copy(k, 0)
     shifted(k, 0, 0)
~~~

The check likely passes. kv.pv 6 comes after both products of tile 5 on PE, so the k_cache load follows their reads, and consts.pool 5 orders the keys_c row before cross shifted. Neither wait closes a cycle.

~~~text
tile_stack_whispd_granmoe_helium.py: 46 modules, 1606 lines
Relative error of output 0 in the simulator: 4.685e-03
Relative error of output 1 in the simulator: 5.064e-03
Relative error of output 2 in the simulator: 6.052e-03
1 passed
~~~

The fix was run again with one part left out at a time (lines of the changed kernel):
- src/helium/loads.py:2: needed; without it: E   concourse.bass_interp.WorkerRaceCondition: Worker process crashed during simulation: 1 (exit code 1), 2 (exit code 1), 3 (exit code 1), 4 (exit code 1), 5 (exit code 1), 6 (exit code 1), 8 (exit c
- src/whispd/cross_attn.py:59: needed; without it: E   concourse.bass_interp.WorkerRaceCondition: Worker process crashed during simulation: 1 (exit code 1), 2 (exit code 1), 5 (exit code 1), 7 (exit code 1)

## Why

The change fails as a data race. In src/schedule.py it puts the "heads" project ahead of both tile-5 products, so heads.pe 2 in READ_OUT (src/helium/loads.py) no longer covers their reads of wck and wcv, which k_cache overlaps. The printed error names k_cache and wck. A second order is lost: the row 64 memset of keys_c moves behind piece 0, and no PE wait for consts.pool 5 precedes cross shifted. The run with waits for kv.pv 6 and consts.pool 5 passed. Leaving out either one failed again, though those printed messages are cut off before the tiles.

For these two pairs, a later access without a covering wait failed here; in the source before and the version that passed, it stands behind a count raised after the earlier access.

Read before the verdict: src/schedule.py:1-80, src/whispd/cross_kv.py:1-70, src/whispd/self_attn.py:1-80, src/common/exchange.py:1-80, src/whispd/cross_attn.py:1-80, src/whispd/cross_q.py:1-40, src/common/context.py:1-60, lib/concourse/race_detector.pyi:112-190.
